# Will this change to a Trainium2 kernel pass its check?

The kernel runs 3 model parts in a row (tinystar, lstm, stablelm) on the 8 cores of one Trainium2 chip. It is written with Tile and Bass and kept as a source tree under src/, which a build step joins into one file. The check builds it, runs it in the instruction-level simulator with the race detector on, and compares the outputs with a reference. The source before the change passes.

## The change

~~~diff
--- a/src/duet.py
+++ b/src/duet.py
@@ -51,19 +51,17 @@
     def spread(self, g):
         return lambda s: self.decode.spread(s, g)
     def pieces(self):
-        low, high = (0, 1), (2, 3)
+        every = range(4)
         return (
-            (self.second_drive, self.pump(2), self.drive(1, low), self.turn(2)),
-            (self.drive(1, high), self.own_inputs, self.columns, self.pump(2), self.drive(2, low)),
-            (self.product(0), self.drive(2, (2,)), self.first_rows, self.pump(2), self.drive(2, (3,)),
-             self.turned_rows(0), self.turn(2), self.warm(4)),
-            (self.statistics, self.drive(3, range(4), (0,))),
-            (self.own_columns, self.qkv(0), self.drive(3, range(4), (1,)), self.turn(2)),
-            (self.turn(2), self.pump(4), self.qkv(1), self.turn(1), self.rotate, self.turn(1), self.warm(4)),
-            (self.product(1), self.queries, self.decode.prepare, self.pump(2), self.turn(4), self.scores(0), self.turned_rows(1),
-             self.scores(1), self.rows(0)),
-            (self.pump(4), self.product(2), self.rows(1), self.scores(2), self.weigh(0), self.weigh(1),
-             self.turned_rows(2), self.scores(3), self.rows(2, 3), self.spread(0), self.spread(1)),
+            (self.second_drive, self.pump(2), self.drive(1, every), self.turn(2)),
+            (self.drive(2, every), self.own_inputs, self.columns, self.pump(3), self.turn(2)),
+            (self.product(0), self.first_rows, self.pump(3), self.turned_rows(0), self.turn(2), self.warm(7)),
+            (self.statistics, self.pump(2), self.drive(3, every)),
+            (self.own_columns, self.pump(2), self.qkv(0), self.qkv(1), self.rotate),
+            (self.product(1), self.queries, self.decode.prepare, self.pump(4), self.scores(0), self.turned_rows(1)),
+            (self.scores(1), self.scores(2), self.rows(0, 1), self.weigh(0), self.weigh(1)),
+            (self.pump(4), self.product(2), self.scores(3), self.turned_rows(2), self.rows(2, 3), self.weigh(2), self.weigh(3), self.spread(0),
+             self.spread(1)),
         )
     def sends(self):
         ls, sl, gather = self.ls, self.sl, self.exchange.gather
@@ -79,9 +77,7 @@
             start.start_state(s, arena, c, ls)
             c.table(s, Act.Exp)
             load.small(s, self.ins, sl, self.vectors)
-            s.sp.wait(s.act, s.act.n)
-            self.stream.pump(s, 2)
-            self.keys.turn(s, 4)
+            self.keys.turn(s, 6)
         for n, (pieces, sends) in enumerate(zip(self.pieces(), self.sends())):
             steps.run(lanes, arena, c, ls, n, self.exchange, pieces, sends)
             if n == 3:
@@ -106,9 +102,6 @@
     def mix(self):
         d = self.decode
         with Section(self.lanes, "mix") as s:
-            self.stream.pump(s, len(self.stream.loads) - self.stream.sent)
-            d.weigh(s, 2)
-            d.weigh(s, 3)
             d.mix(s, 0)
             self.product(3)(s)
             d.new_weights(s, 0)
--- a/src/lstm/steps.py
+++ b/src/lstm/steps.py
@@ -1,4 +1,5 @@
 from src.common.order import Section
+from src.common.warm import warm
 from src.lstm import cell
 def run(lanes, arena, c, p, n, exchange, pieces, after):
     i, t = divmod(n, 2)
@@ -7,6 +8,8 @@
         if n == 0:
             state = p.h0t
             cell.back(s, arena, p, 0, 0, state)
+            warm(s, arena, 4, c.ident[:], p.w_back[:, 0, :], 8)
+            s.done(s.pe, c.ident)
             cell.drive(s, arena, c, p, 0, (0, 1, 2), (0,))
             first = most = s.pe.n
             cell.drive(s, arena, c, p, 0, (3,), (0,))
--- a/src/schedule.py
+++ b/src/schedule.py
@@ -32,7 +32,7 @@
     start = [c0.over(slots[6]), h0a.over(slots[0]), h0b.over(slots[1]), *rest]
     heads = [*(half.over(slots[0]) for half in w_q), *(half.over(slots[1]) for half in w_k)]
     w_v = [half.over(slots[6]) for half in w_v]
-    return [*first, *second[:3], *keys[:9], *second[3:], *values[:2], w_back, w_in, *keys[9:], *start, *heads[:2], *w_v, *heads[2:], *values[2:12], *w_o, *values[12:]]
+    return [*first, second[0], *keys[:4], *second[1:3], *keys[4:6], *second[3:], *values[:2], w_back, w_in, *keys[6:], *start, *heads[:2], *w_v, *heads[2:], *values[2:12], *w_o, *values[12:]]
 def run(tc, ins, outs):
     nc = tc.nc
     arena, lanes = Arena(nc), Lanes(tc, DMAS)
@@ -47,6 +47,6 @@
     buffers = [*(t[:] for t in (*ts.kvall, *ts.htx, ts.partx, *ls.xt, *ls.state, sl.x, *sl.mixall, *sl.y2all)), *outputs.buffers()]
     with Exchange(tc, SENDS, buffers) as exchange:
         hand_over = lambda s, ready: lstm_start.turned(s, arena, c, ls, ready)
-        tinystar.run(lanes, arena, c, ts, stream, exchange, ins, vectors, ls.y0, hand_over, lambda s: keys.turn(s, 14))
+        tinystar.run(lanes, arena, c, ts, stream, exchange, ins, vectors, ls.y0, hand_over, lambda s: keys.turn(s, 20))
         Duet(lanes, arena, c, ls, sl, keys, stream, exchange, ins, vectors).run(outputs)
 
--- a/src/stablelm/attend.py
+++ b/src/stablelm/attend.py
@@ -2,7 +2,7 @@
 from src.common.types import P, Act, Alu, Axis
 from src.stablelm.config import CHUNK, E, HEADS, OWN, PARTS, PER, SCALE
 from src.stablelm.heads import regroup
-SCORES, MIX = (4, 5, 0, 1), (2, 3, 4, 5)
+SCORES = MIX = (4, 5, 0, 1)
 class Decode:
     def __init__(self, nc, arena, c, p):
         self.nc, self.arena, self.c, self.p = nc, arena, c, p
@@ -120,8 +120,8 @@
         rows = slice(half * 64, half * 64 + 64)
         for g in (2 * half, 2 * half + 1):
             self.follow(s, s.pe, "taken", g)
-        s.claim(s.pe, half)
-        ps = self.arena.bank(half)[rows, 0:OWN]
+        s.claim(s.pe, 2 + half)
+        ps = self.arena.bank(2 + half)[rows, 0:OWN]
         for h in range(HEADS):
             last = nc.tensor.matmul(ps[:, h * E:(h + 1) * E], lhsT=p.m1[:, h, rows], rhs=p.stack[:], start=h == 0, stop=h == 3, skip_group_check=True)
         n = s.pe.mark(last)
@@ -138,7 +138,7 @@
         out = self.arena.bank16(7)[:, 0:P]
         n = moves.turn(s, self.c, out, [p.mixb[rows, u * P:(u + 1) * P] for u in range(2)], rows)
         s.give(7, s.dve, moves.copy_after(s, s.dve, p.mixt[half][:].rearrange("p u b -> p (u b)"), out, (s.pe, n)))
-        s.done(s.pe, p.m1, p.stack, p.mixb, self.c.ident, self.arena.pairs[0], self.arena.pairs[3])
+        s.done(s.pe, p.m1, p.stack, p.mixb, self.c.ident, self.arena.pairs[1], self.arena.pairs[3])
         s.hand(s.dve, p.mixt[half])
-        s.done(s.dve, p.mix32, p.mixb, p.stat, p.qkv, self.arena.pairs[0], self.arena.pairs[3])
+        s.done(s.dve, p.mix32, p.mixb, p.stat, p.qkv, self.arena.pairs[1], self.arena.pairs[3])
 
--- a/src/tinystar/layers.py
+++ b/src/tinystar/layers.py
@@ -7,12 +7,12 @@
         exchange.gather(p.kvall[l][:], p.kv[:])
         if l == 0:
             start.later(lanes, arena, c, p, ins, gap, vectors)
-        attend.run(lanes, arena, c, p, l, stream, (7, 10)[l])
+        attend.run(lanes, arena, c, p, l, stream, (9, 11)[l])
         if l == 0:
             start.second_vectors(lanes, arena, c, p)
             lanes.nc.gpsimd.memset(p.qt[E:E + 1, :, :], 0.0)
         if l == 0:
-            ffn.run(lanes, arena, c, p, l, stream, exchange, (5, 4, 2))
+            ffn.run(lanes, arena, c, p, l, stream, exchange, (0, 4, 2))
         else:
-            ffn.run(lanes, arena, c, p, l, stream, exchange, (3, 10, 0), y, tail, beside)
+            ffn.run(lanes, arena, c, p, l, stream, exchange, (0, 13, 0), y, tail, beside)
 
~~~

## Review

The diff reorders the Duet pieces, drops one wait in duet.py, and in stablelm/attend.py moves MIX from banks 2, 3, 4, 5 to 4, 5, 0, 1 and the bank of the m1 matmul from pair 0 to pair 1. From the duet.py hunks: in what order do pieces and sends run, and what do pump, turn, drive and warm call?

~~~text
$ cat -n src/duet.py | sed -n '1,80p'
1	from src.common import norm
2	from src.common.order import Section
3	from src.common.types import Act
4	from src.common.warm import warm
5	from src.lstm import cell, project, start, steps
6	from src.stablelm import attend, heads, load, output
7	class Duet:
8	    def __init__(self, lanes, arena, c, ls, sl, keys, stream, exchange, ins, vectors):
9	        self.lanes, self.arena, self.c, self.ls, self.sl, self.stream, self.exchange = lanes, arena, c, ls, sl, stream, exchange
10	        self.keys, self.decode = keys, attend.Decode(lanes.nc, arena, c, sl)
11	        self.own, self.vectors, self.ins = lanes.dma(), vectors, ins
12	    def turn(self, n):
13	        return lambda s: self.keys.turn(s, n)
14	    def pump(self, n):
15	        return lambda s: self.stream.pump(s, n)
16	    def drive(self, i, quarters, step=(0, 1)):
17	        return lambda s: cell.drive(s, self.arena, self.c, self.ls, i, quarters, step)
18	    def second_drive(self, s):
19	        self.drive(0, range(4), (1,))(s)
20	    def columns(self, s):
21	        load.columns(s, self.arena, self.c, self.sl, 4)
22	    def warm(self, n):
23	        def piece(s):
24	            warm(s, self.arena, 5, self.c.ident[:], self.ls.w_back[:, 0, :], n)
25	            s.done(s.pe, self.c.ident)
26	        return piece
27	    def own_inputs(self, s):
28	        project.own_columns(s, self.c, self.ls, s.dve)
29	    def product(self, i):
30	        return lambda s: project.product(s, self.arena, self.c, self.ls, i, 7)
31	    def turned_rows(self, i):
32	        return lambda s: project.turned(s, self.arena, self.c, self.ls, i, 7)
33	    def first_rows(self, s):
34	        project.first_rows(s, self.arena, self.c, self.ls, 6)
35	    def statistics(self, s):
36	        heads.statistics(s, self.sl)
37	    def own_columns(self, s):
38	        load.own_input(s, self.c, self.sl, self.own)
39	    def qkv(self, part):
40	        return lambda s: heads.project(s, self.arena, self.c, self.sl, part)
41	    def rotate(self, s):
42	        heads.rotate(s, self.sl)
43	    def queries(self, s):
44	        heads.spread(s, self.arena, self.c, self.sl, self.decode)
45	    def scores(self, g):
46	        return lambda s: self.decode.scores(s, g)
47	    def rows(self, *groups):
48	        return lambda s: self.decode.rows(s, *groups)
49	    def weigh(self, g):
50	        return lambda s: self.decode.weigh(s, g)
51	    def spread(self, g):
52	        return lambda s: self.decode.spread(s, g)
53	    def pieces(self):
54	        low, high = (0, 1), (2, 3)
55	        return (
56	            (self.second_drive, self.pump(2), self.drive(1, low), self.turn(2)),
57	            (self.drive(1, high), self.own_inputs, self.columns, self.pump(2), self.drive(2, low)),
58	            (self.product(0), self.drive(2, (2,)), self.first_rows, self.pump(2), self.drive(2, (3,)),
59	             self.turned_rows(0), self.turn(2), self.warm(4)),
60	            (self.statistics, self.drive(3, range(4), (0,))),
61	            (self.own_columns, self.qkv(0), self.drive(3, range(4), (1,)), self.turn(2)),
62	            (self.turn(2), self.pump(4), self.qkv(1), self.turn(1), self.rotate, self.turn(1), self.warm(4)),
63	            (self.product(1), self.queries, self.decode.prepare, self.pump(2), self.turn(4), self.scores(0), self.turned_rows(1),
64	             self.scores(1), self.rows(0)),
65	            (self.pump(4), self.product(2), self.rows(1), self.scores(2), self.weigh(0), self.weigh(1),
66	             self.turned_rows(2), self.scores(3), self.rows(2, 3), self.spread(0), self.spread(1)),
67	        )
68	    def sends(self):
69	        ls, sl, gather = self.ls, self.sl, self.exchange.gather
70	        rows = lambda i: lambda: self.outputs.rows(self.exchange, ls, i)
71	        tokens, store = lambda: self.outputs.tokens(self.exchange, ls), self.outputs
72	        return ((), (tokens,), (lambda: gather(sl.x[:], ls.first[:]), store.store_tokens), (), (rows(0),), (),
73	                (rows(1), lambda: store.store_rows(0)), (rows(2),))
74	    def run(self, outputs):
75	        self.outputs = outputs
76	        lanes, arena, c, ls, sl = self.lanes, self.arena, self.c, self.ls, self.sl
77	        start.send_inputs(ls, self.exchange)
78	        with Section(lanes, "start_state") as s:
79	            start.start_state(s, arena, c, ls)
80	            c.table(s, Act.Exp)
~~~

Pieces run by step, sends follow, and lines 18 and 56 show second_drive before drive(1). The diff moves scores(0), scores(2) and qkv(1) to other steps, and it drops a wait in start_state and weigh(2), weigh(3) in mix. From the attend.py hunk: which banks do scores, rows, weigh and spread take, and what do they follow?

~~~text
$ cat -n src/stablelm/attend.py | sed -n '1,80p'
1	from src.common import moves
2	from src.common.types import P, Act, Alu, Axis
3	from src.stablelm.config import CHUNK, E, HEADS, OWN, PARTS, PER, SCALE
4	from src.stablelm.heads import regroup
5	SCORES, MIX = (4, 5, 0, 1), (2, 3, 4, 5)
6	class Decode:
7	    def __init__(self, nc, arena, c, p):
8	        self.nc, self.arena, self.c, self.p = nc, arena, c, p
9	        self.counts = {}
10	    def note(self, s, lane, *key):
11	        self.counts.setdefault((s, *key), []).append((lane, lane.n))
12	    def follow(self, s, lane, *key):
13	        for other, n in self.counts.get((s, *key), ()):
14	            lane.wait(other, n)
15	    def prepare(self, s):
16	        for px in self.p.px:
17	            s.dve.mark(self.nc.vector.memset(px[:], 0.0))
18	        self.note(s, s.dve, "cleared")
19	        s.done(s.dve, *self.p.px)
20	    def scores(self, s, g):
21	        nc, p, bank = self.nc, self.p, SCORES[g]
22	        s.claim(s.pe, bank)
23	        ps = self.arena.bank(bank)[:, 0:P].rearrange("p (h b) -> p h b", b=PER)
24	        for keys in p.keys[PARTS * g:PARTS * (g + 1)]:
25	            s.claim(s.pe, ("turned", keys.name))
26	        self.follow(s, s.pe, "queries")
27	        for b in range(g * PER, (g + 1) * PER):
28	            keys = p.keys[b // CHUNK]
29	            for t in range(2):
30	                last = nc.tensor.matmul(ps[:, :, b % PER], lhsT=keys[:, b % CHUNK, :, t], rhs=p.qx[:, t, :, b], start=b % PER + t == 0,
31	                                        stop=b % PER + t == PER, skip_group_check=True)
32	        s.pe.mark(last)
33	        self.note(s, s.pe, "scored", g)
34	        for keys in p.keys[PARTS * g:PARTS * (g + 1)]:
35	            s.give(keys.name, s.pe)
36	        s.done(s.pe, p.qx, self.arena.pairs[bank // 2], *p.keys[PARTS * g:PARTS * (g + 1)])
37	    def turned_scores(self, g):
38	        return self.arena.bank(SCORES[g])[:, P:2 * P]
39	    def rows(self, s, *groups):
40	        p, counts = self.p, []
41	        for g in groups:
42	            self.follow(s, s.act, "scored", g)
43	            counts.append(moves.copy(s, s.act, p.scores[:, g, :], self.arena.bank(SCORES[g])[:, 0:P]))
44	            s.done(s.act, p.scores, self.arena.pairs[SCORES[g] // 2])
45	        for g, n in zip(groups, counts):
46	            s.pe.wait(s.act, n)
47	            s.pe.mark(self.nc.tensor.transpose(self.turned_scores(g), p.scores[:, g, :], self.c.ident32[:]))
48	            self.note(s, s.pe, "rows", g)
49	            s.done(s.pe, p.scores, self.arena.pairs[SCORES[g] // 2], self.c.ident32)
50	    def weigh(self, s, g):
51	        nc, p, pair = self.nc, self.p, self.arena.pairs[SCORES[g] // 2]
52	        col = lambda i: p.stat[:, i, g:g + 1]
53	        self.follow(s, s.dve, "rows", g)
54	        s.dve.mark(nc.vector.reduce_max(col(1), self.turned_scores(g), axis=Axis.X))
55	        s.dve.wait_self()
56	        n = s.dve.mark(nc.vector.tensor_scalar(col(1), col(1), col(0), -SCALE, Alu.max, Alu.mult))
57	        s.act.wait(s.dve, n)
58	        s.act.mark(nc.scalar.activation(p.weights[:, g, :], self.turned_scores(g), Act.Exp, bias=col(1), scale=SCALE, accum_out=col(3)))
59	        s.act.mark(nc.scalar.activation(col(2), col(0), Act.Exp, bias=col(1), scale=SCALE))
60	        s.give(SCORES[g], s.act)
61	        self.note(s, s.act, "weighed", g)
62	        s.done(s.dve, p.stat, pair)
63	        s.done(s.act, p.stat, p.weights, pair)
64	    def spread(self, s, g):
65	        nc, p = self.nc, self.p
66	        col = lambda i: p.stat[:, i, g:g + 1]
67	        self.follow(s, s.dve, "weighed", g)
68	        s.dve.mark(nc.vector.tensor_tensor(col(4), col(3), col(2), Alu.add))
69	        s.dve.wait_self()
70	        s.dve.mark(nc.vector.reciprocal(col(4), col(4)))
71	        s.dve.wait_self()
72	        s.dve.mark(nc.vector.tensor_scalar(p.weights[:, g, :], p.weights[:, g, :], col(4), None, Alu.mult))
73	        s.dve.mark(nc.vector.tensor_tensor(col(5), col(2), col(4), Alu.mult))
74	        s.dve.wait_self()
75	        s.dve.mark(nc.vector.transpose(p.back[:, g, :], p.weights[:, g, :]))
76	        s.dve.wait_self()
77	        src = p.back[:, g, :].rearrange("p (r s b) -> p r s b", r=2, s=2)
78	        out = p.px[g][:].rearrange("p r (h s) b -> p h r s b", s=2)
79	        s.act.wait(s.dve, s.dve.n)
80	        self.follow(s, s.act, "cleared")
~~~

Lines 9 to 14 key each count by section, so follow finds nothing from an earlier section; scores claims SCORES banks and weigh gives them at line 60. The diff renames the MIX banks to 4, 5, 0, 1 and moves the bank of the m1 matmul from half to 2 + half. Reading on in the same file: who claims MIX banks and when, and what orders px, m1 and the banks inside mix?

~~~text
$ cat -n src/stablelm/attend.py | sed -n '80,146p'
80	        self.follow(s, s.act, "cleared")
81	        for h in range(HEADS):
82	            rows = slice(h * PER, (h + 1) * PER)
83	            moves.copy(s, s.dve if h < 2 else s.act, out[rows, h], src[rows])
84	        for lane in (s.act, s.dve):
85	            self.note(s, lane, "spread", g)
86	            s.done(lane, p.stat, p.weights, p.back, p.px[g])
87	    def mix(self, s, g):
88	        nc, p, bank = self.nc, self.p, MIX[g]
89	        s.claim(s.pe, bank)
90	        self.follow(s, s.pe, "spread", g)
91	        ps = self.arena.bank(bank)[:, 0:8 * PER]
92	        for b in range(g * PER, (g + 1) * PER):
93	            values, at = p.values[b // CHUNK], b % PER * 8
94	            s.arrived(s.pe, values)
95	            for pair in range(2):
96	                last = nc.tensor.matmul(ps[:, at:at + 8], lhsT=values[:, b % CHUNK, pair * P:(pair + 1) * P], rhs=p.px[g][:, pair, :, b % PER],
97	                                        start=at == 0 and pair == 0, stop=b % PER == PER - 1 and pair == 1, skip_group_check=True)
98	        s.pe.mark(last)
99	        self.note(s, s.pe, "mixed", g)
100	        s.done(s.pe, p.px[g], self.arena.pairs[bank // 2], *p.values[PARTS * g:PARTS * (g + 1)])
101	    def take(self, s, g):
102	        p, pair = self.p, self.arena.pairs[MIX[g] // 2]
103	        src = self.arena.bank(MIX[g])[:, 0:8 * PER].rearrange("p (b h s) -> p s h b", h=HEADS, s=2)
104	        for t, lane in enumerate((s.act, s.dve)):
105	            rows = slice(t * E, (t + 1) * E)
106	            self.follow(s, lane, "mixed", g)
107	            moves.copy(s, lane, p.m1[rows, :, g * PER:(g + 1) * PER], src[rows, t])
108	            self.note(s, lane, "taken", g)
109	            s.give(MIX[g], lane)
110	            s.done(lane, p.m1, pair)
111	    def new_weights(self, s, half):
112	        rows = slice(half * 64, half * 64 + 64)
113	        for g in (2 * half, 2 * half + 1):
114	            self.follow(s, s.dve, "spread", g)
115	        s.dve.wait_self()
116	        s.claim(s.pe, 6)
117	        s.give(6, s.dve, regroup(s, self.p, self.arena.bank(6), self.p.stat[:, 5, :], self.p.stat[:, 6, :], half, rows))
118	    def finish(self, s, half):
119	        nc, p = self.nc, self.p
120	        rows = slice(half * 64, half * 64 + 64)
121	        for g in (2 * half, 2 * half + 1):
122	            self.follow(s, s.pe, "taken", g)
123	        s.claim(s.pe, half)
124	        ps = self.arena.bank(half)[rows, 0:OWN]
125	        for h in range(HEADS):
126	            last = nc.tensor.matmul(ps[:, h * E:(h + 1) * E], lhsT=p.m1[:, h, rows], rhs=p.stack[:], start=h == 0, stop=h == 3, skip_group_check=True)
127	        n = s.pe.mark(last)
128	        heads = lambda t: t.rearrange("p (h e) -> p h e", e=E)
129	        new = heads(p.qkv[rows, 2 * OWN:])
130	        s.claim(s.dve, "qkv")
131	        s.dve.wait_self()
132	        s.dve.mark(nc.vector.tensor_tensor(heads(p.mix32[rows, :]), new, p.stat[rows, 6, :].unsqueeze(2).to_broadcast([64, HEADS, E]), Alu.mult))
133	        s.dve.wait_self()
134	        s.dve.wait(s.pe, n)
135	        n = s.dve.mark(nc.vector.tensor_tensor(p.mixb[rows, :], p.mix32[rows, :], ps, Alu.add))
136	        s.claim(s.pe, 7)
137	        s.pe.wait(s.dve, n)
138	        out = self.arena.bank16(7)[:, 0:P]
139	        n = moves.turn(s, self.c, out, [p.mixb[rows, u * P:(u + 1) * P] for u in range(2)], rows)
140	        s.give(7, s.dve, moves.copy_after(s, s.dve, p.mixt[half][:].rearrange("p u b -> p (u b)"), out, (s.pe, n)))
141	        s.done(s.pe, p.m1, p.stack, p.mixb, self.c.ident, self.arena.pairs[0], self.arena.pairs[3])
142	        s.hand(s.dve, p.mixt[half])
143	        s.done(s.dve, p.mix32, p.mixb, p.stat, p.qkv, self.arena.pairs[0], self.arena.pairs[3])
~~~

Mix claims MIX[g], take gives it from two lanes, and finish at line 123 claims its bank with no give in lines 111 to 143; the order of mix against weigh was not shown there. Section is imported from src.common.order at duet.py line 2: how do claim, give, done, hand, arrived and mark order within and across sections?

~~~text
$ cat -n src/common/order.py | sed -n '1,80p'
1	class Lane:
2	    def __init__(self, engine, sem):
3	        self.engine, self.sem, self.n, self.seen = engine, sem, 0, {}
4	    def mark(self, inst, by=1):
5	        inst.then_inc(self.sem, by)
6	        self.n += by
7	        return self.n
8	    def wait(self, other, n):
9	        if n > self.seen.get(other, 0):
10	            self.engine.wait_ge(other.sem, n)
11	            self.seen[other] = n
12	    def wait_self(self):
13	        self.wait(self, self.n)
14	class Lanes:
15	    def __init__(self, tc, dmas):
16	        nc = tc.nc
17	        self.tc, self.nc = tc, nc
18	        self.spare = [tc.alloc_semaphore(f"dma{i}") for i in range(dmas)]
19	        self.pe = Lane(nc.tensor, tc.alloc_semaphore("lane_pe"))
20	        self.act = Lane(nc.scalar, tc.alloc_semaphore("lane_act"))
21	        self.dve = Lane(nc.vector, tc.alloc_semaphore("lane_dve"))
22	        self.pool = Lane(nc.gpsimd, tc.alloc_semaphore("lane_pool"))
23	        self.sp = Lane(nc.sync, None)
24	        self.dmas = []
25	    def dma(self):
26	        lane = Lane(None, self.spare.pop(0))
27	        self.dmas.append(lane)
28	        return lane
29	class Section:
30	    def __init__(self, lanes, name):
31	        self.lanes, self.name, self.keys, self.credits, self.arrivals = lanes, name, {}, {}, {}
32	        self.ends, self.hands, self.banks = {}, [], {}
33	        self.pe, self.act, self.dve, self.pool, self.sp = lanes.pe, lanes.act, lanes.dve, lanes.pool, lanes.sp
34	    def _all(self):
35	        return [self.pe, self.act, self.dve, self.pool, self.sp, *self.lanes.dmas]
36	    def __enter__(self):
37	        for lane in self._all():
38	            lane.n, lane.seen = 0, {}
39	        self.guard = self.lanes.tc.tile_critical(name=self.name, done=self.keys)
40	        self.guard.__enter__()
41	        return self
42	    def done(self, lane, *tensors):
43	        self.banks.update({(lane, t.name): (lane.n, t) for t in tensors if t.name.startswith("banks")})
44	        self.ends.setdefault(lane, {}).update((t.name, t) for t in tensors if not t.name.startswith("banks"))
45	    def hand(self, lane, *tensors, skip=0):
46	        self.hands.append((lane, lane.n + skip, tensors))
47	    def alone(self, c, lane, *tensors):
48	        self.hand(lane, *tensors)
49	        lane.mark(lane.engine.copy(c.spark[:], c.minus_half[:]) if lane is self.act else lane.engine.engine_nop())
50	    def early(self, lane, *tensors):
51	        lane.engine.clobber_nop([lane.engine.lower_ap(t[:]) for t in tensors])
52	    def give(self, what, lane, n=None):
53	        self.credits.setdefault(what, []).append((lane, lane.n if n is None else n))
54	    def claim(self, lane, *what):
55	        for one in what:
56	            for other, n in self.credits.pop(one, ()):
57	                lane.wait(other, n)
58	    def arrived(self, lane, tensor):
59	        for dma, n in self.arrivals.get(tensor.name, ()):
60	            lane.wait(dma, n)
61	    def load(self, lane, out, in_, *tensors, engine=None, run=None):
62	        cap = {"max_dma_last_dim": run} if run else {}
63	        n = lane.mark((engine or self.lanes.nc.sync).dma_start(out=out, in_=in_, **cap), 16)
64	        if tensors:
65	            self.done(lane, *tensors)
66	        return n
67	    def __exit__(self, *args):
68	        if args[0] is None:
69	            for (lane, _), (n, bank) in self.banks.items():
70	                self.keys.setdefault((lane.sem, n), []).append(bank[:])
71	            for lane, n, tensors in self.hands:
72	                self.keys.setdefault((lane.sem, min(n, lane.n)), []).extend(t[:] for t in tensors)
73	            for lane in self._all():
74	                if lane.n:
75	                    self.keys.setdefault((lane.sem, lane.n), []).extend(t[:] for t in self.ends.get(lane, {}).values())
76	        return self.guard.__exit__(*args)
~~~

Order inside a section is manual: claim waits only on credits given earlier in program order, and done keys feed later sections. The diff now runs qkv(0), qkv(1) and rotate in one section; duet.py lines 40 and 42 send these to heads. What do they wait for and give?

~~~text
$ cat -n src/stablelm/heads.py | sed -n '1,80p'
1	from src.common import moves, norm
2	from src.common.types import P, Alu, Axis
3	from src.stablelm.config import BATCH, E, EPS, GROUPS, HEADS, KT, OWN, PER, ROT
4	def halves(p):
5	    x = p.x[:].rearrange("b r n -> b (r n)")
6	    return [x[:, h * 512:(h + 1) * 512] for h in range(2)]
7	def statistics(s, p):
8	    norm.stats(s, halves(p), p, EPS)
9	    s.hand(s.dve, p.x)
10	def turned(s, arena, c, p):
11	    ready = [norm.centre(s, p.xn[:, h * 512:(h + 1) * 512], x, p) for h, x in enumerate(halves(p))]
12	    s.done(s.dve, p.mv, p.rstd, p.xn, p.x)
13	    for h, lane in enumerate((s.dve, s.act)):
14	        n = norm.turn(s, c, 6 + h, arena.bank16(6 + h), [p.xn[:, k * P:(k + 1) * P] for k in range(4 * h, 4 * h + 4)], ready[h])
15	        lane.wait(s.pe, n)
16	        scaled(s, lane, arena, p, h)
17	    s.done(s.pe, p.xn, c.ident, arena.pairs[3])
18	def scaled(s, lane, arena, p, h):
19	    ps = arena.bank16(6 + h)
20	    for k in (*range(4 * h, 4 * h + 4), *range(8 + 4 * h, 12 + 4 * h)):
21	        i = k % 4
22	        norm.scale(s, lane, p.ht[:, k, :], ps[:, i * P:(i + 1) * P], p.vec[:, k:k + 1], p.vec[:, KT + k:KT + k + 1])
23	    s.give(6 + h, lane)
24	    s.give(("ht", h), lane)
25	    s.done(lane, p.ht, p.vec, arena.pairs[3])
26	def project(s, arena, c, p, n):
27	    nc = s.lanes.nc
28	    bank, cols = 6 + n % 2, slice(n * OWN, (n + 1) * OWN)
29	    s.claim(s.pe, bank)
30	    ps = arena.bank(bank)[:, 0:OWN]
31	    for h in range(2):
32	        s.claim(s.pe, ("ht", h))
33	        for k in (*range(4 * h, 4 * h + 4), *range(8 + 4 * h, 12 + 4 * h)):
34	            nc.tensor.matmul(ps, lhsT=p.ht[:, k, :], rhs=p.w[n][:, k, :], start=k == 0, stop=False)
35	    k = s.pe.mark(nc.tensor.matmul(ps, lhsT=c.ones[:, 0:P], rhs=p.bias[:, cols], start=False, stop=True))
36	    s.give(p.w[n].name, s.pe, k)
37	    lane = s.dve if n % 2 else s.act
38	    s.give(bank, lane, moves.copy_after(s, lane, p.qkv[:, cols], ps, (s.pe, k)))
39	    s.give("qkv", lane)
40	    s.hand(s.pe, p.ht)
41	    s.done(s.pe, p.w[n], p.bias, c.ones, arena.pairs[3])
42	    s.done(lane, p.qkv, arena.pairs[3])
43	def rotate(s, p):
44	    nc = s.lanes.nc
45	    x = p.qkv[:, 0:2 * OWN].rearrange("p (h t r) -> p h t r", h=2 * HEADS, r=ROT)[:, :, 0:2, :]
46	    a, b = (p.rot[:, i, :].rearrange("p (h t r) -> p h t r", t=2, r=ROT) for i in range(2))
47	    s.dve.wait_self()
48	    s.dve.mark(nc.vector.tensor_tensor(a, x, p.cs[:, 0:2, :].unsqueeze(1).to_broadcast([P, 2 * HEADS, 2, ROT]), Alu.mult))
49	    for t in range(2):
50	        one = p.cs[:, 2 + t:3 + t, :].to_broadcast([P, 2 * HEADS, ROT])
51	        s.dve.mark(nc.vector.tensor_tensor(b[:, :, t, :], x[:, :, 1 - t, :], one, Alu.mult))
52	    s.dve.wait_self()
53	    n = s.dve.mark(nc.vector.tensor_tensor(x, a, b, Alu.add))
54	    s.dve.wait_self()
55	    q, k = p.qkv[:, 0:OWN], p.qkv[:, OWN:2 * OWN]
56	    s.dve.mark(nc.vector.tensor_tensor(k, q, k, Alu.mult))
57	    s.dve.wait_self()
58	    s.dve.mark(nc.vector.tensor_reduce(p.stat[:, 7, :], k.rearrange("p (h e) -> p h e", e=E), axis=Axis.X, op=Alu.add))
59	    moves.copy_after(s, s.act, p.qd[:], q, (s.dve, n))
60	    s.done(s.dve, p.qkv, p.rot, p.cs, p.stat)
61	    s.done(s.act, p.qkv, p.qd)
62	def regroup(s, p, ps, values, out, picks, rows=slice(0, P)):
63	    nc, n = s.lanes.nc, rows.stop - rows.start
64	    spread = p.conv[:, picks, 0:n].rearrange("p (c j) -> p c j", j=PER)
65	    cols = n // PER
66	    first = rows.start // PER
67	    wide = values[:, first:first + cols].unsqueeze(2).to_broadcast([P, cols, PER])
68	    k = s.dve.mark(nc.vector.tensor_tensor(spread, wide, p.place[:].unsqueeze(1).to_broadcast([P, cols, PER]), Alu.mult))
69	    s.pe.wait(s.dve, k)
70	    k = s.pe.mark(nc.tensor.matmul(ps[rows, 0:GROUPS], lhsT=p.conv[:, picks, 0:n], rhs=p.quarter[:], start=True, stop=True))
71	    k = moves.copy_after(s, s.dve, out[rows], ps[rows, 0:GROUPS], (s.pe, k))
72	    s.done(s.pe, p.conv, p.quarter)
73	    s.done(s.dve, p.conv, p.place, p.stat)
74	    return k
75	def spread(s, arena, c, p, decode):
76	    cleared = s.dve.mark(s.lanes.nc.vector.memset(p.qx[:], 0.0))
77	    ps = arena.bank16(6)[:, 0:2 * P]
78	    s.claim(s.pe, 6)
79	    n = moves.turn(s, c, ps, [p.qd[:, t::2] for t in range(2)])
80	    for h, lane in enumerate((s.dve, s.act, s.dve, s.act)):
~~~

Rotate (lines 43 to 58) reads q and k on dve, waits on dve alone and claims no "qkv"; project(0) writes q on act (lines 37 and 38) and project(1) writes k on dve. The old sections separated qkv(0) from rotate; the diff puts them in one. From the steps.py hunk: where does run place pieces, and does a dve wait on act fall between qkv(0) and rotate?

~~~text
$ cat -n src/lstm/steps.py | sed -n '1,60p'
1	from src.common.order import Section
2	from src.lstm import cell
3	def run(lanes, arena, c, p, n, exchange, pieces, after):
4	    i, t = divmod(n, 2)
5	    with Section(lanes, f"step{n}") as s:
6	        s.early(s.pe, arena.pairs[i % 2])
7	        if n == 0:
8	            state = p.h0t
9	            cell.back(s, arena, p, 0, 0, state)
10	            cell.drive(s, arena, c, p, 0, (0, 1, 2), (0,))
11	            first = most = s.pe.n
12	            cell.drive(s, arena, c, p, 0, (3,), (0,))
13	            ready = s.pe.n
14	            s.done(s.pe, state)
15	        else:
16	            state = p.state[(n - 1) // 2]
17	            first, most, ready = cell.back(s, arena, p, i, t, state[:, (n - 1) % 2])
18	            s.hand(s.pe, state)
19	        cell.advance(s, arena, p, i, t, most, ready)
20	        s.sp.wait(s.pe, first)
21	        for piece in pieces:
22	            piece(s)
23	    exchange.gather(p.state[i][:, t], p.send[t][:])
24	    for piece in after:
25	        piece()
~~~

Lines 21 and 22 run the pieces one after another after cell.advance, so in step 4 no other piece falls between qkv(0), qkv(1) and rotate. Still open is a wait hidden in copy_after, used by project line 38, or in own_input, named in duet.py line 38. Where in src/ are copy_after, own_input and claims of "qkv" defined or used?

~~~text
$ grep -rnE 'def copy_after|def own_input|"qkv"|copy_after\(|heads\.turned|heads\.rotate|def turned|\.qkv\b' src
src/duet.py:27:    def own_inputs(self, s):
src/duet.py:31:    def turned_rows(self, i):
src/duet.py:42:        heads.rotate(s, self.sl)
src/duet.py:61:            (self.own_columns, self.qkv(0), self.drive(3, range(4), (1,)), self.turn(2)),
src/duet.py:62:            (self.turn(2), self.pump(4), self.qkv(1), self.turn(1), self.rotate, self.turn(1), self.warm(4)),
src/duet.py:90:                    heads.turned(s, arena, c, sl)
src/duet.py:120:            self.qkv(2)(s)
src/tinystar/start.py:25:    moves.copy_after(s, s.act, p.maskt[:].rearrange("p j n -> p (j n)"), ps, (s.pe, n))
src/tinystar/ffn.py:63:        moves.copy_after(s, lane, p.part[:, cols], out, (s.pe, n))
src/tinystar/attend.py:32:        self.valued = moves.copy_after(s, s.act, p.vt[:, :, 0:E], ps[:, 0:JT * E].rearrange("p (j e) -> p j e", e=E), (s.pe, n))
src/tinystar/attend.py:63:        n = moves.copy_after(s, s.act, p.qt[E:E + 1, g, cols], ps[:, cols], (s.pe, s.pe.mark(last)))
src/tinystar/attend.py:122:            self.readers[3] = (s.dve, moves.copy_after(s, s.dve, p.mix[u * E:(u + 1) * E, k:k + n, :], src, (s.pe, self.back[g])))
src/common/moves.py:12:def copy_after(s, lane, out, in_, *counts):
src/lstm/start.py:5:def turned(s, arena, c, p, ready):
src/lstm/start.py:12:        moves.copy_after(s, lane, out[:, first:first + n], src, (s.pe, k))
src/lstm/start.py:28:    moves.copy_after(s, s.dve, by_core(p.h0t[:]), natural(ps[:, 0:KT * SEQS]), (s.pe, n))
src/lstm/start.py:33:    moves.copy_after(s, s.act, by_core(p.cell[0][:].unsqueeze(1)), natural(ps[:, 0:SEQS]), (s.pe, n))
src/lstm/project.py:27:def turned(s, arena, c, p, i, bank):
src/lstm/project.py:31:    s.give(bank, s.act, moves.copy_after(s, s.act, p.y1[i][:].rearrange("p t u -> p (t u)"), ps, (s.pe, n)))
src/lstm/project.py:39:    s.give(bank, s.dve, moves.copy_after(s, s.dve, p.first[:], ps, (s.pe, n)))
src/stablelm/plan.py:33:        self.qkv = early.take("sl_qkv", [P, 3 * OWN], F32)
src/stablelm/attend.py:37:    def turned_scores(self, g):
src/stablelm/attend.py:129:        new = heads(p.qkv[rows, 2 * OWN:])
src/stablelm/attend.py:130:        s.claim(s.dve, "qkv")
src/stablelm/attend.py:140:        s.give(7, s.dve, moves.copy_after(s, s.dve, p.mixt[half][:].rearrange("p u b -> p (u b)"), out, (s.pe, n)))
src/stablelm/attend.py:143:        s.done(s.dve, p.mix32, p.mixb, p.stat, p.qkv, self.arena.pairs[0], self.arena.pairs[3])
src/stablelm/load.py:40:def own_input(s, c, p, lane):
src/stablelm/heads.py:10:def turned(s, arena, c, p):
src/stablelm/heads.py:38:    s.give(bank, lane, moves.copy_after(s, lane, p.qkv[:, cols], ps, (s.pe, k)))
src/stablelm/heads.py:39:    s.give("qkv", lane)
src/stablelm/heads.py:42:    s.done(lane, p.qkv, arena.pairs[3])
src/stablelm/heads.py:45:    x = p.qkv[:, 0:2 * OWN].rearrange("p (h t r) -> p h t r", h=2 * HEADS, r=ROT)[:, :, 0:2, :]
src/stablelm/heads.py:55:    q, k = p.qkv[:, 0:OWN], p.qkv[:, OWN:2 * OWN]
src/stablelm/heads.py:59:    moves.copy_after(s, s.act, p.qd[:], q, (s.dve, n))
src/stablelm/heads.py:60:    s.done(s.dve, p.qkv, p.rot, p.cs, p.stat)
src/stablelm/heads.py:61:    s.done(s.act, p.qkv, p.qd)
src/stablelm/heads.py:71:    k = moves.copy_after(s, s.dve, out[rows], ps[rows, 0:GROUPS], (s.pe, k))
src/stablelm/heads.py:83:        s.give(6, lane, moves.copy_after(s, lane, p.qx[rows, :, h, :], src, (s.pe, n), (s.dve, cleared)))
~~~

The grep puts copy_after at moves.py line 12, own_input at load.py line 40, and heads.turned at duet.py line 90; the single claim of "qkv" in src/ is stablelm/attend.py line 130, in finish. From the duet.py hunks: is heads.turned in a section apart from step 4, and what claims banks in mix after the change?

~~~text
$ cat -n src/duet.py | sed -n '74,134p'
74	    def run(self, outputs):
75	        self.outputs = outputs
76	        lanes, arena, c, ls, sl = self.lanes, self.arena, self.c, self.ls, self.sl
77	        start.send_inputs(ls, self.exchange)
78	        with Section(lanes, "start_state") as s:
79	            start.start_state(s, arena, c, ls)
80	            c.table(s, Act.Exp)
81	            load.small(s, self.ins, sl, self.vectors)
82	            s.sp.wait(s.act, s.act.n)
83	            self.stream.pump(s, 2)
84	            self.keys.turn(s, 4)
85	        for n, (pieces, sends) in enumerate(zip(self.pieces(), self.sends())):
86	            steps.run(lanes, arena, c, ls, n, self.exchange, pieces, sends)
87	            if n == 3:
88	                norm.power(lanes, c, sl, self.exchange.cc.last_trigger)
89	                with Section(lanes, "centre") as s:
90	                    heads.turned(s, arena, c, sl)
91	        self.mix()
92	        outputs.rows(self.exchange, ls, 3)
93	        for half in range(2):
94	            self.exchange.gather(sl.mixall[half][:].rearrange("p r u b -> p r (u b)"), sl.mixt[half][:].rearrange("p u b -> p (u b)"))
95	        for i in range(1, 4):
96	            outputs.store_rows(i)
97	        with Section(lanes, "warm") as s:
98	            warm(s, arena, 0, self.c.ident[:], sl.w[2][:, 0:2, :], 5)
99	            s.done(s.pe, sl.w[2], self.c.ident)
100	        for half in range(2):
101	            output.run(lanes, arena, sl, half)
102	            rows = slice(half * 64, half * 64 + 64)
103	            self.exchange.to_first(sl.y2all[half][rows], sl.y2[half][rows], lambda r: sl.y2all[half][rows, r, :])
104	        for half in range(2):
105	            outputs.store_last(sl.y2all[half], half)
106	    def mix(self):
107	        d = self.decode
108	        with Section(self.lanes, "mix") as s:
109	            self.stream.pump(s, len(self.stream.loads) - self.stream.sent)
110	            d.weigh(s, 2)
111	            d.weigh(s, 3)
112	            d.mix(s, 0)
113	            self.product(3)(s)
114	            d.new_weights(s, 0)
115	            d.mix(s, 1)
116	            self.turned_rows(3)(s)
117	            d.spread(s, 2)
118	            d.take(s, 0)
119	            d.take(s, 1)
120	            self.qkv(2)(s)
121	            d.finish(s, 0)
122	            d.spread(s, 3)
123	            d.mix(s, 2)
124	            d.mix(s, 3)
125	            d.new_weights(s, 1)
126	            d.take(s, 2)
127	            d.take(s, 3)
128	            d.finish(s, 1)
129	            s.sp.wait(s.dve, s.dve.n)
~~~

Line 89 gives heads.turned its own section, "centre", before step 4. In mix, lines 112 to 128 use banks 4, 5, 0, 1 for mixes and 2, 3 for finish after the change. Between qkv(0) and rotate in step 4, no dve wait on act is printed so far. Next from heads.py line 38: does copy_after at moves.py line 12 itself make dve wait on act?

~~~text
$ cat -n src/common/moves.py | sed -n '1,30p'
1	from src.common.types import P
2	def turn(s, c, out, tiles, rows=slice(0, P)):
3	    n, at = rows.stop - rows.start, 0
4	    for t in tiles:
5	        cols = t.shape[-1]
6	        last = s.lanes.nc.tensor.transpose(out[0:cols, at:at + n], t, c.ident[rows, rows])
7	        at += n
8	    return s.pe.mark(last)
9	def copy(s, lane, out, in_):
10	    nc = s.lanes.nc
11	    return lane.mark((nc.scalar.copy if lane is s.act else nc.vector.tensor_copy)(out, in_))
12	def copy_after(s, lane, out, in_, *counts):
13	    for other, n in counts:
14	        lane.wait(other, n)
15	    return copy(s, lane, out, in_)
~~~

Lines 12 to 15 wait just on the counts handed in, so project's copies add no dve wait on act before rotate. That hazard likely fires. Still open is the stream order and the slot reuse that the schedule.py hunk changes. Which loads share slots, and what fixes the load order that pump follows?

~~~text
$ cat -n src/schedule.py | sed -n '1,52p'
1	from src.common.arena import Arena
2	from src.common.consts import Consts
3	from src.common.exchange import Exchange
4	from src.common.order import Lanes
5	from src.common.stream import RING, Stream
6	from src.duet import Duet
7	from src.outputs import Outputs
8	from src.lstm import load as lstm_load
9	from src.lstm import start as lstm_start
10	from src.lstm.config import STEPS
11	from src.lstm.plan import Plan as LstmPlan
12	from src.stablelm import load as stablelm_load
13	from src.stablelm.keys import Keys
14	from src.stablelm.plan import Plan as StablelmPlan
15	from src.tinystar import layers as tinystar
16	from src.tinystar import load as tinystar_load
17	from src.tinystar.plan import Plan as TinystarPlan
18	SENDS = 2 + 2 * 2 + 2 + STEPS + 1 + 1 + STEPS // 2 + 2 + 2
19	DMAS = RING + 4
20	def all_loads(ins, c, ts, ls, sl):
21	    first, second = tinystar_load.loads(ins, ts, 0), tinystar_load.loads(ins, ts, 1)
22	    keys = stablelm_load.cache(sl.raw, ins["stablelm_k_past"])
23	    values = stablelm_load.cache(sl.values, ins["stablelm_v_past"])
24	    w_q, w_k, w_v, w_o = stablelm_load.weights(ins, sl)
25	    slots = ts.slots.tensors
26	    for i, load in enumerate(values[12:]):
27	        load.over(sl.keys[i])
28	    for i, slot in ((0, 5), (2, 2), (4, 3), (6, 4)):
29	        for load in values[i:i + 2]:
30	            load.over(slots[slot])
31	    w_back, w_in, h0a, h0b, c0, *rest = lstm_load.loads(ins, c, ls)
32	    start = [c0.over(slots[6]), h0a.over(slots[0]), h0b.over(slots[1]), *rest]
33	    heads = [*(half.over(slots[0]) for half in w_q), *(half.over(slots[1]) for half in w_k)]
34	    w_v = [half.over(slots[6]) for half in w_v]
35	    return [*first, *second[:3], *keys[:9], *second[3:], *values[:2], w_back, w_in, *keys[9:], *start, *heads[:2], *w_v, *heads[2:], *values[2:12], *w_o, *values[12:]]
36	def run(tc, ins, outs):
37	    nc = tc.nc
38	    arena, lanes = Arena(nc), Lanes(tc, DMAS)
39	    ts, ls, sl = TinystarPlan(arena), LstmPlan(arena), StablelmPlan(arena)
40	    stream = Stream(lanes)
41	    def first(s, c):
42	        tinystar_load.first(s, ins, c, ts, lanes.dma())
43	    c = Consts(lanes, arena, first)
44	    outputs = Outputs(nc, outs, c.pid)
45	    stream.add(all_loads(ins, c, ts, ls, sl))
46	    keys, vectors = Keys(sl), lanes.dma()
47	    buffers = [*(t[:] for t in (*ts.kvall, *ts.htx, ts.partx, *ls.xt, *ls.state, sl.x, *sl.mixall, *sl.y2all)), *outputs.buffers()]
48	    with Exchange(tc, SENDS, buffers) as exchange:
49	        hand_over = lambda s, ready: lstm_start.turned(s, arena, c, ls, ready)
50	        tinystar.run(lanes, arena, c, ts, stream, exchange, ins, vectors, ls.y0, hand_over, lambda s: keys.turn(s, 14))
51	        Duet(lanes, arena, c, ls, sl, keys, stream, exchange, ins, vectors).run(outputs)
~~~

Line 26 lays values 12 on over sl.keys, and line 35 fixes the load order that pump follows; the lines do not show how pump waits for a slot. Stream is imported at line 5 from src/common/stream.py. Does pump make sp wait on a reader that could be later in the same section, and is an overrun of the load list possible?

~~~text
$ cat -n src/common/stream.py | sed -n '1,60p'
1	RING = 10
2	class Load:
3	    def __init__(self, tensor, *copies, run=None):
4	        self.tensor, self.copies, self.names, self.run = tensor, copies, [tensor.name], run
5	    def over(self, *tensors):
6	        self.names += [t.name for t in tensors]
7	        return self
8	class Slots:
9	    def __init__(self, tensors):
10	        self.tensors, self.put, self.got = tensors, 0, 0
11	    def free(self, s, *tensors):
12	        s.hand(s.pe, *tensors)
13	        for t in tensors:
14	            s.give(t.name, s.pe)
15	    def load(self, view):
16	        self.put += 1
17	        t = self.tensors[(self.put - 1) % len(self.tensors)]
18	        return Load(t, (t[:], view), run=1536)
19	    def halves(self, low, high):
20	        load = self.load(low)
21	        half = load.tensor.shape[0] // 2
22	        return Load(load.tensor, (load.tensor[0:half], low), (load.tensor[half:], high), run=1536)
23	    def take(self):
24	        self.got += 1
25	        return self.tensors[(self.got - 1) % len(self.tensors)]
26	class Stream:
27	    def __init__(self, lanes):
28	        self.lanes = lanes
29	        self.rings = [lanes.dma() for i in range(RING)]
30	        self.loads, self.sent = [], 0
31	    def add(self, loads):
32	        self.loads += loads
33	    def pump(self, s, n=1):
34	        for load in self.loads[self.sent:self.sent + n]:
35	            lane = self.rings[self.sent % RING]
36	            s.sp.wait(lane, lane.n)
37	            s.claim(s.sp, *load.names)
38	            for out, in_ in load.copies:
39	                s.load(lane, out, in_, run=load.run)
40	            s.hand(lane, load.tensor)
41	            s.arrivals.setdefault(load.tensor.name, []).append((lane, lane.n))
42	            self.sent += 1
~~~

Lines 34 to 42 slice the load list, so an overrun is harmless; sp waits on its own ring and on credits given earlier in program order. Also open is keys.turn, moved by the duet.py and schedule.py hunks and imported in schedule.py line 13. Which bank and which loads does it wait for?

~~~text
$ cat -n src/stablelm/keys.py | sed -n '1,50p'
1	from src.common.types import F32
2	from src.stablelm.config import CHUNK
3	BLOCK = 4
4	class Keys:
5	    def __init__(self, p):
6	        self.p, self.next = p, 0
7	    def turn(self, s, n):
8	        for q in range(self.next, self.next + n):
9	            i, at = q * BLOCK // CHUNK, q * BLOCK % CHUNK
10	            raw, keys = self.p.raw[i], self.p.keys[i]
11	            s.arrived(s.dve, raw)
12	            s.dve.wait_self()
13	            src = raw[:, at:at + BLOCK, :].rearrange("p b n -> p (b n)").bitcast(F32)
14	            out = keys[:, at:at + BLOCK].rearrange("p b n t -> p (b n t)").bitcast(F32)
15	            s.give(("turned", keys.name), s.dve, s.dve.mark(s.lanes.nc.vector.transpose(out, src)))
16	            s.done(s.dve, raw, keys)
17	        self.next += n
~~~

Keys.turn is a dve transpose that uses no bank and waits on arrivals of its own section, so it adds no act wait; whether each raw tile arrives before its moved turn was not shown. The hazard that likely fires is sl.qkv in step 4; slot order in the stream, key-turn arrivals and bank 4 in the new warm call stay open. Does the check report this race?

## Verdict

1. The change puts qkv(0), qkv(1) and rotate into one section, step4. Before, qkv(0) ran in step4 and qkv(1) and rotate in step5 (duet.py 61-62), so done on p.qkv (heads.py 42; order.py 73-75) ordered act's write before the later section.
2. Now project(0) copies q into p.qkv on act (heads.py 37-38), project(1) copies k on dve. Rotate reads q and k on dve after wait_self alone (45-48) and overwrites part of both at 53. It does not claim "qkv"; the single claim is in finish (stablelm/attend.py 130).
3. No hidden order: copy_after waits only on its given pe count (moves.py 12-15); pieces run back to back (steps.py 21-22). Project(1) claims bank 7, project(0) gives bank 6; heads.turned gave its credits in section centre (duet.py 89-90). The dve wait on pe covers the matmuls, not act's copy. This is the risk that weighs most, and it likely fires.
4. Mix banks: mixes use 4, 5, 0, 1, finish 2 and 3, regroup 6 (as does qkv(2)), turn 7 (as do product(3) and turned_rows(3)); the shared 6 and 7 are claimed and given inside mix; pair 1 is declared done. The bank question is closed inside that section.
5. values[12:] over keys 0-3: the last pump(4) stands in step7. Claims see earlier credits of their section; cross-section order likely holds. This stays open and weighs light.
6. Key-turn arrivals, load counts and the warm call on bank 4 in step 0 remain open, weighed as less likely.

Forecast: data race.

## The check

~~~text
tile_stack_tinystar_lstm_stablelm.py: 35 modules, 1677 lines
E   concourse.bass_interp.WorkerRaceCondition: Worker process crashed during simulation: 1 (exit code 1), 2 (exit code 1), 3 (exit code 1), 4 (exit code 1), 5 (exit code 1), 6 (exit code 1), 7 (exit code 1), 8 (exit code 1)
E   Worker 1 raised bass_rust.RaceCondition: Single-core race (core 0)
E   READ(timed_kernel/sl_qkv_241) without proper synchronization with prior op WRITE(timed_kernel/sl_qkv_241) which is Activation instruction #187, but this READ is only synchronized with Activation instructions through #186.
E   Prior Instruction I-3555 : ACT TensorCopy wait:S[Pool_88]>=10 out=[dt.float32@timed_kernel/sl_qkv_241_set:[[768, 128], [1, 256]]] in=[dt.float32@banks67_set:[[1024, 128], [1, 256]]]  update:S[lane_act]++1 layer=timed_kernel
E   Current Instruction I-3576 : DVE TensorTensor wait:S[lane_dve]>=228 out=[dt.float32@timed_kernel/sl_rot_242_set:[[256, 128], [1, 128]]] in=[dt.float32@timed_kernel/sl_qkv_241_set:[[768, 128], [64, 8], [1, 16]], dt.float32@timed_kernel/sl_cs_178_set:[[32, 128], [0, 8], [1, 16]]] op=AluOpType.mult  update:S[lane_dve]++1 layer=timed_kernel
E   Prior WRITE AP: PhysicalAccessPattern(ap=[[768, 128], [1, 256]], offset=0, dtype=dt.float32, dynamic_ap_info=None, memref='timed_kernel/sl_qkv_241', memsetref='timed_kernel/sl_qkv_241_set', shape_register=None, bass_ap=None)
E   Current READ AP: PhysicalAccessPattern(ap=[[768, 128], [64, 8], [1, 16]], offset=0, dtype=dt.float32, dynamic_ap_info=None, memref='timed_kernel/sl_qkv_241', memsetref='timed_kernel/sl_qkv_241_set', shape_register=None, bass_ap=None)
E   Shadow view of prior WRITE:1269
E   Shadow view of current READ:1280
E   Prior Instruction Traceback:
E     File "test_sim_stack_tinystar_lstm_stablelm.py", line 1161, in test_tile_stack_tinystar_lstm_stablelm
E       _rtest()
E     File "test_sim_stack_tinystar_lstm_stablelm.py", line 867, in test_tile_stack_tinystar_lstm_stablelm
E       _ret = tile_stack_tinystar_lstm_stablelm_kernel(tc, ins, outs)
E     File "src/main.py:10, in tile_stack_tinystar_lstm_stablelm_kernel
E       schedule__run(tc, ins, outs)
E     File "src/schedule.py:51, in schedule__run
E       duet__Duet(lanes, arena, c, ls, sl, keys, stream, exchange, ins, vectors).run(outputs)
E     File "src/duet.py:82, in run
E       lstm_steps__run(lanes, arena, c, ls, n, self.exchange, pieces, sends)
E     File "src/lstm/steps.py:25, in lstm_steps__run
E       piece(s)
E     File "src/duet.py:40, in <lambda>
E       return lambda s: stablelm_heads__project(s, self.arena, self.c, self.sl, part)
E     File "src/stablelm/heads.py:38, in stablelm_heads__project
E       s.give(bank, lane, common_moves__copy_after(s, lane, p.qkv[:, cols], ps, (s.pe, k)))
E     File "src/common/moves.py:15, in common_moves__copy_after
E       return common_moves__copy(s, lane, out, in_)
E     File "src/common/moves.py:11, in common_moves__copy
E       return lane.mark((nc.scalar.copy if lane is s.act else nc.vector.tensor_copy)(out, in_))
E   Current Instruction Traceback:
E     File "test_sim_stack_tinystar_lstm_stablelm.py", line 1161, in test_tile_stack_tinystar_lstm_stablelm
E       _rtest()
E     File "test_sim_stack_tinystar_lstm_stablelm.py", line 867, in test_tile_stack_tinystar_lstm_stablelm
E       _ret = tile_stack_tinystar_lstm_stablelm_kernel(tc, ins, outs)
E     File "src/main.py:10, in tile_stack_tinystar_lstm_stablelm_kernel
E       schedule__run(tc, ins, outs)
E     File "src/schedule.py:51, in schedule__run
E       duet__Duet(lanes, arena, c, ls, sl, keys, stream, exchange, ins, vectors).run(outputs)
E     File "src/duet.py:82, in run
...
E     File "src/stablelm/heads.py:48, in stablelm_heads__rotate
E       s.dve.mark(nc.vector.tensor_tensor(a, x, p.cs[:, 0:2, :].unsqueeze(1).to_broadcast([common_types__P, 2 * stablelm_config__HEADS, 2, stablelm_config__ROT]), common_types__Alu.mult))
E   caused by RuntimeError: in instruction I-3576: OpDebugInfo(OpDebugInfoData { op_name: None, tensorizer_id: None, filename: Some("tile_stack_tinystar_lstm_stablelm.py"), lineno: Some(536), bass_funcname: Some("stablelm_heads__rotate"), kernel_name: Some("test_tile_stack_tinystar_lstm_stablelm:timed_kernel"), 
E   (The other workers' errors are in this exception's `raised`, and on stderr.)
1 failed
~~~

## Finding the cause

The check answered the open question: yes, the race on sl_qkv is reported between the act copy of project (heads.py 38) and the dve read of rotate (heads.py 48). The patch makes rotate claim the "qkv" credits that project gives at heads.py 39. Is that the one missing order, or does the check report a further fault behind it?

The message names a dve TensorTensor read of sl_qkv that is synchronized with Activation instructions through #186, while Activation #187, the copy at heads.py line 38, writes columns 0 to 255 of it. Rotate (heads.py lines 45 to 48) reads both q and k on dve but waits on dve alone; project(0) writes q on act (lines 37 and 38). The duet.py hunk set it off: it puts qkv(0), qkv(1) and rotate together in step4. Before, qkv(0) ended in step4 and rotate ran in step5, so the done keys of p.qkv at line 42 carried the order. Inside one section none of that acts, and the "qkv" credit given at line 39 has its single claim in finish (stablelm/attend.py line 130), which runs in mix.

~~~diff
--- a/src/stablelm/heads.py
+++ b/src/stablelm/heads.py
@@ -41,6 +41,7 @@
     s.done(s.pe, p.w[n], p.bias, c.ones, arena.pairs[3])
     s.done(lane, p.qkv, arena.pairs[3])
 def rotate(s, p):
+    s.claim(s.dve, "qkv")
     nc = s.lanes.nc
     x = p.qkv[:, 0:2 * OWN].rearrange("p (h t r) -> p h t r", h=2 * HEADS, r=ROT)[:, :, 0:2, :]
     a, b = (p.rot[:, i, :].rearrange("p (h t r) -> p h t r", t=2, r=ROT) for i in range(2))
~~~

The race on sl_qkv should go away, since dve then waits on the act count that project(0) credits before rotate reads q. No cycle is likely, as copy_after makes the act copy wait on pe alone. The check likely passes; the stream order and the key turns, which were not closed, are where a further fault could still show.

~~~text
tile_stack_tinystar_lstm_stablelm.py: 35 modules, 1678 lines
Relative error of output 0 in the simulator: 4.581e-03
Relative error of output 1 in the simulator: 4.905e-03
Relative error of output 2 in the simulator: 5.984e-03
1 passed
~~~

## Why

The change to src/duet.py puts qkv(0), qkv(1) and rotate into the one section step4. In src/stablelm/heads.py, project(0) copies q into p.qkv on act (line 38), project(1) copies k on dve, and rotate reads both on dve with no wait there on act's copy. Before, qkv(0) ran in step4 and rotate in step5. The check reported RaceCondition on sl_qkv: the dve read in rotate was synchronized with Activation instructions through #186, and the write was #187. With one added line, s.claim(s.dve, "qkv") in rotate, and the rest of the change kept, the check passed. To carry away: in these runs, the dve read of q held when act's copy lay in an earlier section or rotate claimed "qkv" in the same one, and raced with neither.

Read before the verdict: src/duet.py:1-80, src/stablelm/attend.py:1-80, src/stablelm/attend.py:80-146, src/common/order.py:1-80, src/stablelm/heads.py:1-80, src/lstm/steps.py:1-60, src/duet.py:74-134, src/common/moves.py:1-30, src/schedule.py:1-52, src/common/stream.py:1-60, src/stablelm/keys.py:1-50.
